# Will this change to a Trainium2 kernel pass its check?

The kernel runs 3 model parts in a row (falcon3, mt5d, qwen306) on the 8 cores of one Trainium2 chip. It is written with Tile and Bass and kept as a source tree under src/, which a build step joins into one file. The check builds it, runs it in the instruction-level simulator with the race detector on, and compares the outputs with a reference. The source before the change passes.

## The change

~~~diff
--- a/src/common/exchange.py
+++ b/src/common/exchange.py
@@ -49,6 +49,8 @@
     env.exchanges.open(name, dst)
 def gather(env, name, src):
     env.exchanges.send(name, src, "repeat", "R p f -> S p R f")
+def stack(env, name, src):
+    env.exchanges.send(name, src, "repeat", "R p f -> S (R p) f")
 def collect(env, name, src):
     env.exchanges.collect(name, src)
 def spread(env, name, src):
--- a/src/common/norm.py
+++ b/src/common/norm.py
@@ -18,20 +18,4 @@
 def column_sums(env, out, parts):
     for i, part in enumerate(parts):
         env.nc.tensor.matmul(out, lhsT=env.sb["ones"][:], rhs=part, start=i == 0, stop=i == len(parts) - 1)
-def apply_norm(env, out, xg, r, K, T):
-    env.nc.vector.tensor_tensor(out, xg, r.unsqueeze(1).to_broadcast([128, K, T]), ALU.mult)
-def begin_norm(env, x, gain, K, T, tmp):
-    nc = env.nc
-    nc.scalar.activation(tmp["sq"], x, mybir.ActivationFunctionType.Square)
-    nc.vector.tensor_tensor(tmp["xg"], x, gain.unsqueeze(2).to_broadcast([128, K, T]), ALU.mult)
-def norm(env, out, K, T, width, tmp, bank):
-    ps = env.ps.tile([128, T], F32, bank, "norm")
-    column_sums(env, ps[:], [tmp["sq"][:, k, :] for k in range(K)])
-    inv_rms(env, tmp["r"], ps[:], width)
-    yield cost(K, T), 0.6 + T / 600
-    cut = K // 2 if T > 64 else K
-    for lo, hi in ((0, cut), (cut, K)):
-        if lo < hi:
-            apply_norm(env, out[:, lo:hi, :], tmp["xg"][:, lo:hi, :], tmp["r"], hi - lo, T)
-    yield 0, 0.25 + cut * T / 900
 
--- a/src/mt5d/ffn.py
+++ b/src/mt5d/ffn.py
@@ -54,9 +54,9 @@
     nc.scalar.copy(sb[f"m_y1n_{s}"][:, 0:384], nat[:, 0:3, :].rearrange("p k n -> p (k n)"))
     nc.vector.tensor_copy(sb[f"m_y1n_{s}"][:, 384:768], nat[:, 3:6, :].rearrange("p k n -> p (k n)"))
     exchange.gather(env, f"m3_{s}", sb[f"m_y1n_{s}"][:])
-    env.weaver.signal(f"m3_{s}", 6.0)
+    env.weaver.signal(f"m3_{s}", 3.5)
     yield cost(6, 128), 0
     yield f"m3_{s}"
     rows = env.outs[1].rearrange("(r p) n -> p r n", r=8)
-    nc.sync.dma_start(out=rows, in_=sb[f"m_y1all_{s}"][:])
+    nc.scalar.dma_start(out=rows, in_=sb[f"m_y1all_{s}"][:])
 
--- a/src/qwen306/attention.py
+++ b/src/qwen306/attention.py
@@ -1,33 +1,34 @@
 from concourse import mybir
 from src.common import gains
 from src.common.arena import BF16, F32
-from src.common.norm import begin_norm, inv_rms, norm
+from src.common.norm import inv_rms, inverse
 from src.common.pe import cost, mm_group, transpose
 from src.common.softmax import softmax
 from src.qwen306 import config as c
 ALU = mybir.AluOpType
 ACT = mybir.ActivationFunctionType
-def normed(env, x, gain, bank):
-    tmp = {name: env.sb["q_" + name][:] for name in ("sq", "xg", "r")}
-    begin_norm(env, x, gains.of(env, gain), c.K, c.B, tmp)
-    yield 0, 0.4
-    yield from norm(env, env.sb["q_h"][:], c.K, c.B, c.D, tmp, bank)
+def inverse_rms(env, sums):
+    inverse(env, env.sb["q_r"][:], sums, env.sb["q_sq"], c.K, c.D)
 def project(env, bank):
     nc, sb = env.nc, env.sb
-    yield "loaded:q_wv"
+    yield "folded:q_wv"
     ps = env.ps.tile([128, 512], F32, bank, "qkv")
     for i, (w, at) in enumerate((("q_wq", 0), ("q_wq", 128), ("q_wk", 0))):
-        mm_group(nc, ps[:, i * 16 : i * 16 + 16], [(sb[w][:, k, at : at + 128], sb["q_h"][:, k, :]) for k in range(c.K)])
-    mm_group(nc, ps[0:16, 128:256], [(sb["q_h"][:, k, :], sb["q_wv"][:, k, :]) for k in range(c.K)])
-    nc.scalar.activation(sb["q_sq3"][:], ps[:, 0:48], ACT.Square)
+        mm_group(nc, ps[:, i * 16 : i * 16 + 16], [(sb[w][:, k, at : at + 128], sb["q_x"][:, k, :]) for k in range(c.K)])
+        if i == 0:
+            inverse_rms(env, ps[:, 256:272])
+    mm_group(nc, ps[0:16, 128:256], [(sb["q_x"][:, k, :], sb["q_wv"][:, k, :]) for k in range(c.K)])
+    s, row = sb["q_s"], sb["q_r"][:].unsqueeze(1).to_broadcast([128, 3, c.B])
+    nc.vector.tensor_tensor(s[:].rearrange("p (i b) -> p i b", i=3), ps[:, 0:48].rearrange("p (i b) -> p i b", i=3), row, ALU.mult)
+    nc.scalar.activation(sb["q_sq3"][:], s[:], ACT.Square)
     nc.vector.tensor_copy(sb["q_vn"][:], ps[0:16, 128:256])
-    yield cost(24, 16) + cost(8, 128), 0.4
+    yield cost(32, 16) + cost(8, 128), 0.5
     sums = env.ps.tile([128, 48], F32, bank + 1, "sums")
     nc.tensor.matmul(sums[:], lhsT=sb["ones32"][:], rhs=sb["q_sq3"][:], start=True, stop=True)
     r = sb["q_r3"]
     inv_rms(env, r[:], sums[:], c.HEAD)
     for name, cols in (("qwen306_g_qn", slice(0, 32)), ("qwen306_g_kn", slice(32, 48))):
-        nc.vector.scalar_tensor_tensor(sb["q_qk"][:, cols], ps[:, cols], gains.of(env, name), r[:, cols], ALU.mult, ALU.mult)
+        nc.vector.scalar_tensor_tensor(sb["q_qk"][:, cols], s[:, cols], gains.of(env, name), r[:, cols], ALU.mult, ALU.mult)
     yield 0.3, 1.2
     turned = env.ps.tile([128, 48], F32, bank, "turned")
     nc.tensor.matmul(turned[:], lhsT=sb["q_rope"][:], rhs=sb["q_qk"][:], start=True, stop=True)
@@ -50,6 +51,8 @@
     nc.tensor.matmul(new, lhsT=sb["q_maskT"][:], rhs=sb["ident"][0 : c.B, 0 : c.B], start=False, stop=True)
     yield 2.4, 0.2
     yield from softmax(env, [(sb["q_p"][:], s[:, 0 : c.COLS], sb["q_stat"][:])], c.COLS)
+    own = sb["q_p"][:, c.PAST : c.COLS]
+    nc.vector.tensor_tensor(own, own, sb["q_r"][:], ALU.mult)
     yield "loaded:q_v3"
     pt = env.ps.tile([128, 5, 128], BF16, bank, "pt")
     for k in range(5):
--- a/src/qwen306/blocks.py
+++ b/src/qwen306/blocks.py
@@ -1,45 +1,63 @@
 from concourse import mybir
 from src.common import exchange
-from src.common.arena import BF16, F32
+from src.common.arena import F32
 from src.common.exchange import sum8
 from src.common.gate import silu_gate
-from src.common.pe import cost, mm_group, transpose
+from src.common.pe import cost, mm_group
 from src.qwen306 import config as c
-from src.qwen306.attention import normed
+from src.qwen306.attention import inverse_rms
 ALU = mybir.AluOpType
-def shared_sum(env, i, out, w, x, tiles, residual, bank):
+ACT = mybir.ActivationFunctionType
+def out_projection(env, bank):
     nc, sb = env.nc, env.sb
+    yield "loaded:q_wo"
     y = env.ps.tile([128, c.K, c.B], F32, bank, "y")
     for d in range(c.K):
-        mm_group(nc, y[:, d, :], [(w(k, d), x[:, k, :]) for k in range(tiles)])
-    nc.vector.tensor_copy(sb[f"q_send{i}"][:], y[:])
-    exchange.gather(env, f"q{i}", sb[f"q_send{i}"][:].rearrange("p k b -> p (k b)"))
-    env.weaver.signal(f"q{i}", 4.0)
-    yield cost(c.K * tiles, c.B), 0
-    yield f"q{i}"
-    total = sum8(env, sb[f"q_recv{i}"], 128, c.K * c.B, bank + 1, "qsum")
-    nc.vector.tensor_tensor(out, total[:].rearrange("p (k b) -> p k b", k=c.K), residual, ALU.add)
-    yield 0.6, 0.3
+        mm_group(nc, y[:, d, :], [(sb["q_wo"][:, k, d * 128 : d * 128 + 128], sb["q_mix"][:, k, :]) for k in range(c.G)])
+    nc.vector.tensor_copy(sb["q_send0"][:], y[:])
+    exchange.gather(env, "q0", sb["q_send0"][:].rearrange("p k b -> p (k b)"))
+    env.weaver.signal("q0", 4.0)
+    yield cost(c.K * c.G, c.B), 0
+    yield "q0"
+    total = sum8(env, sb["q_recv0"], 128, c.K * c.B, bank + 1, "qsum")
+    nc.vector.tensor_tensor(sb["q_x1"][:], total[:].rearrange("p (k b) -> p k b", k=c.K), sb["q_x"][:], ALU.add)
+    nc.scalar.activation(sb["q_sq"][:], sb["q_x1"][:], ACT.Square)
+    nc.vector.tensor_copy(sb["q_h"][:], sb["q_x1"][:])
+    yield 0.6, 0.5
 def ffn(env, bank):
     nc, sb = env.nc, env.sb
-    yield from normed(env, sb["q_x1"][:], "qwen306_g_m", bank)
-    yield "loaded:q_wu1"
-    gu = env.ps.tile([128, 6, c.B], F32, bank + 1, "gu")
+    yield "folded:q_wu1"
+    gu = env.ps.tile([128, 7, c.B], F32, bank, "gu")
     for m in range(6):
         w, cols = ("q_wg", "q_wu")[m // 3], slice((m % 3) * 128, (m % 3) * 128 + 128)
         mm_group(nc, gu[:, m, :], [(sb[f"{w}{k // 4}"][:, k % 4, cols], sb["q_h"][:, k, :]) for k in range(c.K)])
-    yield cost(48, c.B), 0.2
-    yield from silu_gate(env, sb["q_hid"][:], gu[:, 0:3, :], gu[:, 3:6, :], sb["q_th"][:], 48)
-    yield "loaded:q_wd1"
-    def down(k, d):
-        return sb[f"q_wd{d // 4}"][:, k, d % 4 * 128 : d % 4 * 128 + 128]
-    yield from shared_sum(env, 1, sb["q_y2"][:], down, sb["q_hid"], c.KH, sb["q_x1"][:], bank)
+        if m == 0:
+            inverse_rms(env, gu[:, 6, :])
+    scaled = sb["q_gu"]
+    nc.vector.tensor_tensor(scaled[:], gu[:, 0:6, :], sb["q_r"][:].unsqueeze(1).to_broadcast([128, 6, c.B]), ALU.mult)
+    yield cost(56, c.B), 0.4
+    yield from silu_gate(env, sb["q_hid"][:], scaled[:, 0:3, :], scaled[:, 3:6, :], sb["q_th"][:], 48)
 def output(env, bank):
     nc, sb = env.nc, env.sb
-    ps = env.ps.tile([c.B, c.K, 128], BF16, bank, "out")
+    yield "loaded:q_wd1"
+    send = sb["q_send1"]
+    for i, copy in enumerate((nc.vector.tensor_copy, nc.scalar.copy)):
+        y = env.ps.tile([c.B, 512], F32, bank + i, "y")
+        mm_group(nc, y[:], [(sb["q_hid"][:, k, :], sb[f"q_wd{i}"][:, k, :]) for k in range(c.KH)])
+        copy(send[:, i * 512 : i * 512 + 512], y[:])
+    exchange.stack(env, "q1", send[:])
+    env.weaver.signal("q1", 4.0)
+    yield cost(6, 512), 0
+    totals = [env.ps.tile([c.B, 512], F32, bank + i, "total") for i in range(2)]
     for k in range(c.K):
-        transpose(env, ps[:, k, :], sb["q_y2"][:, k, :])
-    nc.vector.tensor_copy(sb["q_out"][:], ps[:].rearrange("p k n -> p (k n)"))
+        out = totals[k // 4][:, k % 4 * 128 : k % 4 * 128 + 128]
+        nc.tensor.matmul(out, lhsT=sb["q_h"][:, k, :], rhs=sb["ident"][:], start=True, stop=False, skip_group_check=True)
+    yield cost(8, 128), 0
+    yield "q1"
+    for i, copy in enumerate((nc.vector.tensor_copy, nc.scalar.copy)):
+        half = slice(i * 512, i * 512 + 512)
+        nc.tensor.matmul(totals[i][:], lhsT=sb["q_sum"][:], rhs=sb["q_recv1"][:, half], start=False, stop=True, skip_group_check=True)
+        copy(sb["q_out"][:, half], totals[i][:])
     nc.sync.dma_start(out=env.outs[2][:, :], in_=sb["q_out"][:])
     yield 0.6, 0
 
--- a/src/qwen306/cache.py
+++ b/src/qwen306/cache.py
@@ -14,6 +14,12 @@
         out=sb["q_maskT"][:], in_=sb["q_maskT"][:], pattern=[[-4, 4], [-1, 16], [0, 2]],
         compare_op=ALU.is_equal, fill=consts.OFF, base=0, channel_multiplier=1,
     )
+    nc.gpsimd.memset(sb["q_sum"][:], 0.0)
+    for r in range(8):
+        nc.gpsimd.affine_select(
+            out=sb["q_sum"][:], in_=sb["q_sum"][:], pattern=[[-1, c.B]], compare_op=ALU.not_equal, fill=1.0,
+            base=-c.B * r, channel_multiplier=1,
+        )
     nc.gpsimd.memset(sb["q_qb"][:], 0.0)
     nc.gpsimd.memset(sb["q_qf"][:], 0.0)
 def rope_matrix(env):
--- a/src/qwen306/plan.py
+++ b/src/qwen306/plan.py
@@ -21,9 +21,9 @@
         Buf("q_x", [128, c.K, c.B], BF16),
         Buf("q_h", [128, c.K, c.B], BF16),
         Buf("q_sq", [128, c.K, c.B], BF16),
-        Buf("q_xg", [128, c.K, c.B], F32),
         Buf("q_r", [128, c.B], F32),
         Buf("q_r3", [128, 48], F32),
+        Buf("q_s", [128, 48], F32),
         Buf("q_sq3", [128, 48], F32),
         Buf("q_qk", [128, 48], BF16),
         Buf("q_vn", [c.B, 128], BF16),
@@ -35,13 +35,16 @@
         Buf("q_pt", [128, 5, 128], BF16),
         Buf("q_mix", [128, c.G, c.B], BF16),
         Buf("q_x1", [128, c.K, c.B], F32),
+        Buf("q_gu", [128, 2 * c.KH, c.B], F32),
         Buf("q_th", [128, c.KH, c.B], F32),
         Buf("q_hid", [128, c.KH, c.B], BF16),
-        Buf("q_y2", [128, c.K, c.B], BF16),
+        Buf("q_send0", [128, c.K, c.B], BF16),
+        Buf("q_recv0", [128, 8, c.K * c.B], BF16),
+        Buf("q_sum", [128, c.B], BF16),
+        Buf("q_send1", [c.B, c.D], BF16),
+        Buf("q_recv1", [128, c.D], BF16),
         Buf("q_out", [c.B, c.D], BF16),
     ]
-    for i in range(2):
-        a += [Buf(f"q_send{i}", [128, c.K, c.B], BF16), Buf(f"q_recv{i}", [128, 8, c.K * c.B], BF16)]
     return w + a
 def loads(env):
     add, ins = env.stream.add, env.ins
--- a/src/qwen306/tasks.py
+++ b/src/qwen306/tasks.py
@@ -1,29 +1,33 @@
 from concourse import mybir
-from src.common import exchange
+from src.common import exchange, gains
 from src.common.exchange import sum8
+from src.common.norm import fold
 from src.qwen306 import attention, blocks
 from src.qwen306 import config as c
-ALU = mybir.AluOpType
+ACT = mybir.ActivationFunctionType
+def fold_gains(env):
+    for gain, k, weights in (("qwen306_g_a", 0, ("q_wq", "q_wk", "q_wv")), ("qwen306_g_m", 0, ("q_wg0", "q_wu0")), ("qwen306_g_m", 4, ("q_wg1", "q_wu1"))):
+        for w in weights:
+            yield f"loaded:{w}"
+            yield from fold(env, env.sb[w], gains.of(env, gain)[:, k:], c.K if w[-1] in "qkv" else 4)
+            env.weaver.signal(f"folded:{w}", 0.5)
 def take(env, bank):
     nc, sb = env.nc, env.sb
     total = sum8(env, sb["m_yall_s"], 128, 96, bank, "y1")[:].rearrange("p (k t) -> p k t", k=6)
     nc.vector.tensor_copy(sb["q_x"][:, 0:6, :], total)
-    nc.scalar.copy(sb["q_x"][:, 6:8, :], total[:, 0:2, :])
-    yield 0.5, 0.3
+    nc.vector.tensor_copy(sb["q_x"][:, 6:8, :], total[:, 0:2, :])
+    nc.scalar.activation(sb["q_sq"][:, 0:6, :], total, ACT.Square)
+    nc.scalar.activation(sb["q_sq"][:, 6:8, :], total[:, 0:2, :], ACT.Square)
+    yield 0.5, 0.4
 def chain(env, bank):
     yield "m2_s"
     yield from take(env, bank)
     exchange.open(env, "q0", "q_recv0")
-    yield from attention.normed(env, env.sb["q_x"][:], "qwen306_g_a", bank)
     yield from attention.project(env, bank)
     yield "keys"
     yield from attention.attend(env, bank)
     exchange.open(env, "q1", "q_recv1")
-    yield "loaded:q_wo"
-    sb = env.sb
-    def out_proj(k, d):
-        return sb["q_wo"][:, k, d * 128 : d * 128 + 128]
-    yield from blocks.shared_sum(env, 0, sb["q_x1"][:], out_proj, sb["q_mix"], c.G, sb["q_x"][:], bank)
+    yield from blocks.out_projection(env, bank)
     yield from blocks.ffn(env, bank)
     yield from blocks.output(env, bank)
 
--- a/src/schedule.py
+++ b/src/schedule.py
@@ -68,6 +68,7 @@
         ("down_a1", ffn.down_part(env, a, 1, lambda env: env.weaver.signal("shares_a"))),
         ("down_b1", ffn.down_part(env, b, 1, lambda env: env.weaver.signal("shares_b"))),
         ("loads", last_loads(env)),
+        ("fold2", q_tasks.fold_gains(env)),
         ("reduce_a", output.reduce(env, a, "m0_w", "m1_w")),
         ("qwen306", q_tasks.chain(env, 6)),
         ("memory", memory.task(env, 2)),
~~~

## Review

The change replaces the normalisation in qwen306 by folded gains and a late scale, adds exchange.stack with a partition-stacked receive buffer, and moves one output DMA to the scalar queue. How do exchange.py's open, send and collect place the remote data and count the semaphores?

~~~text
$ cat -n src/common/exchange.py | sed -n '1,80p'
1	from concourse import mybir
2	from concourse.replica_groups import get_cc_xor_peer_info
3	from src.common.arena import F32
4	GROUPS = [list(range(8))]
5	ARMS = 128
6	class Exchanges:
7	    def __init__(self, env, cc, declared):
8	        self.env, self.cc, self.declared, self.taken, self.live = env, cc, declared, 0, {}
9	    def sem(self):
10	        self.taken += 1
11	        return self.cc.sems[self.taken - 1]
12	    def open(self, name, dst):
13	        out, word = self.env.sb[dst][:], None
14	        if dst not in self.declared:
15	            word = self.sem()
16	            self.cc.shared_outs = (*self.cc.shared_outs, out)
17	            signal = self.cc.remote_sem_update_broadcast(word, release=[out])
18	            word = (word, signal.ins.remote_sem_inc())
19	        self.live[name] = (dst, word, self.sem())
20	    def send(self, name, src, how, pattern):
21	        dst, word, data = self.live.pop(name)
22	        self.env.lend(src)
23	        cc, out = self.cc, self.env.sb[dst][:]
24	        if word is not None:
25	            cc.wait_inc(*word, block_collective=True)
26	        inc = cc.remote_dma_broadcast_einops(out, src, remote_sem=data, **{how: pattern})
27	        cc.wait_inc(data, inc, acquire=[out])
28	    def collect(self, name, src):
29	        dst, word, data = self.live.pop(name)
30	        self.env.lend(src)
31	        cc, out, arrivals = self.cc, self.env.sb[dst][:], 0
32	        cc.wait_inc(*word, block_collective=True)
33	        self.env.nc.gpsimd.tensor_copy(out[:, 0], src)
34	        for rank in range(1, 8):
35	            arrivals += get_cc_xor_peer_info(rank, rank).peer_dma_mask.bit_count()
36	        for arm in self.env.tc.SwitchCoreId([mybir.EngineType.Pool], n=ARMS):
37	            rank = arm.logical % 8
38	            if rank == 0:
39	                cc.wait_inc(data, arrivals, acquire=[out])
40	            else:
41	                to = get_cc_xor_peer_info(arm.logical, rank)
42	                cc.remote_dma(
43	                    out[:, rank], src, remote_sem=data, pid=to.peer_pid, routing_id=to.peer_routing_id,
44	                    dma_engine_mask=to.peer_dma_mask,
45	                )
46	def open(env, name, dst, only_first=False):
47	    if only_first:
48	        env.nc.gpsimd.memset(env.sb[dst][:], 0.0)
49	    env.exchanges.open(name, dst)
50	def gather(env, name, src):
51	    env.exchanges.send(name, src, "repeat", "R p f -> S p R f")
52	def collect(env, name, src):
53	    env.exchanges.collect(name, src)
54	def spread(env, name, src):
55	    env.exchanges.send(name, src, "rearrange", "R p (S f) -> S p R f")
56	def sum8(env, recv, rows, cols, bank, name="sum"):
57	    ps = env.ps.tile([rows, cols], F32, bank, name)
58	    for r in range(8):
59	        env.nc.tensor.matmul(ps[:], lhsT=env.sb["ident"][0:rows, 0:rows], rhs=recv[:, r, :], start=r == 0, stop=r == 7)
60	    return ps
~~~

The lines show that open takes a data semaphore and, unless the destination is declared, a word before it; send calls wait_inc on the word, if there is one, with block_collective=True, and announces the data count with acquire=[out]. Stack uses the same send with one merged axis. How does src/common/norm.py define fold and inverse, and what tiles and shapes do they read and write?

~~~text
$ cat -n src/common/norm.py | sed -n '1,40p'
1	from concourse import mybir
2	from src.common.pe import cost
3	ALU = mybir.AluOpType
4	ACT = mybir.ActivationFunctionType
5	AX = mybir.AxisListType
6	F32 = mybir.dt.float32
7	def inv_rms(env, out, ssq, width):
8	    nc = env.nc
9	    nc.scalar.activation(out, ssq, ACT.Ln, bias=env.sb["eps"][:], scale=1.0 / width)
10	    nc.scalar.activation(out, out, ACT.Exp, scale=-0.5)
11	def fold(env, w, gain, K):
12	    for k in range(K):
13	        env.nc.gpsimd.tensor_scalar(w[:, k, :], w[:, k, :], gain[:, k : k + 1], None, ALU.mult)
14	        yield 0, 0.4
15	def inverse(env, r, sums, sq, K, width):
16	    column_sums(env, sums, [sq[:, k, :] for k in range(K)])
17	    inv_rms(env, r, sums, width)
18	def column_sums(env, out, parts):
19	    for i, part in enumerate(parts):
20	        env.nc.tensor.matmul(out, lhsT=env.sb["ones"][:], rhs=part, start=i == 0, stop=i == len(parts) - 1)
21	def apply_norm(env, out, xg, r, K, T):
22	    env.nc.vector.tensor_tensor(out, xg, r.unsqueeze(1).to_broadcast([128, K, T]), ALU.mult)
23	def begin_norm(env, x, gain, K, T, tmp):
24	    nc = env.nc
25	    nc.scalar.activation(tmp["sq"], x, mybir.ActivationFunctionType.Square)
26	    nc.vector.tensor_tensor(tmp["xg"], x, gain.unsqueeze(2).to_broadcast([128, K, T]), ALU.mult)
27	def norm(env, out, K, T, width, tmp, bank):
28	    ps = env.ps.tile([128, T], F32, bank, "norm")
29	    column_sums(env, ps[:], [tmp["sq"][:, k, :] for k in range(K)])
30	    inv_rms(env, tmp["r"], ps[:], width)
31	    yield cost(K, T), 0.6 + T / 600
32	    cut = K // 2 if T > 64 else K
33	    for lo, hi in ((0, cut), (cut, K)):
34	        if lo < hi:
35	            apply_norm(env, out[:, lo:hi, :], tmp["xg"][:, lo:hi, :], tmp["r"], hi - lo, T)
36	    yield 0, 0.25 + cut * T / 900
~~~

Fold scales weight slices in place on gpsimd, one per step, and inverse sums squares on the tensor engine and takes Ln and Exp on the scalar engine. How does src/qwen306/attention.py use the projected values after project, in particular the value rows, the cache score tile and the softmax columns that q_r will multiply?

~~~text
$ cat -n src/qwen306/attention.py | sed -n '8,80p'
8	ALU = mybir.AluOpType
9	ACT = mybir.ActivationFunctionType
10	def normed(env, x, gain, bank):
11	    tmp = {name: env.sb["q_" + name][:] for name in ("sq", "xg", "r")}
12	    begin_norm(env, x, gains.of(env, gain), c.K, c.B, tmp)
13	    yield 0, 0.4
14	    yield from norm(env, env.sb["q_h"][:], c.K, c.B, c.D, tmp, bank)
15	def project(env, bank):
16	    nc, sb = env.nc, env.sb
17	    yield "loaded:q_wv"
18	    ps = env.ps.tile([128, 512], F32, bank, "qkv")
19	    for i, (w, at) in enumerate((("q_wq", 0), ("q_wq", 128), ("q_wk", 0))):
20	        mm_group(nc, ps[:, i * 16 : i * 16 + 16], [(sb[w][:, k, at : at + 128], sb["q_h"][:, k, :]) for k in range(c.K)])
21	    mm_group(nc, ps[0:16, 128:256], [(sb["q_h"][:, k, :], sb["q_wv"][:, k, :]) for k in range(c.K)])
22	    nc.scalar.activation(sb["q_sq3"][:], ps[:, 0:48], ACT.Square)
23	    nc.vector.tensor_copy(sb["q_vn"][:], ps[0:16, 128:256])
24	    yield cost(24, 16) + cost(8, 128), 0.4
25	    sums = env.ps.tile([128, 48], F32, bank + 1, "sums")
26	    nc.tensor.matmul(sums[:], lhsT=sb["ones32"][:], rhs=sb["q_sq3"][:], start=True, stop=True)
27	    r = sb["q_r3"]
28	    inv_rms(env, r[:], sums[:], c.HEAD)
29	    for name, cols in (("qwen306_g_qn", slice(0, 32)), ("qwen306_g_kn", slice(32, 48))):
30	        nc.vector.scalar_tensor_tensor(sb["q_qk"][:, cols], ps[:, cols], gains.of(env, name), r[:, cols], ALU.mult, ALU.mult)
31	    yield 0.3, 1.2
32	    turned = env.ps.tile([128, 48], F32, bank, "turned")
33	    nc.tensor.matmul(turned[:], lhsT=sb["q_rope"][:], rhs=sb["q_qk"][:], start=True, stop=True)
34	    blocks = sb["q_qb"][:].rearrange("p (c b) n -> p c b n", b=4)
35	    q = turned[:, 0:32].rearrange("p (g c b) -> p c b g", g=2, c=4)
36	    for b in range(4):
37	        nc.vector.tensor_scalar(blocks[:, :, b, 2 * b : 2 * b + 2], q[:, :, b, :], c.SCALE, None, ALU.mult)
38	    nc.scalar.copy(sb["q_kx"][:], turned[:, 32:48])
39	    full = sb["q_qf"][:, :, 0:8].rearrange("p c (b g) -> p c b g", g=2)
40	    nc.scalar.activation(full, q, ACT.Copy, scale=c.SCALE)
41	    yield 0.2, 1.2
42	def attend(env, bank):
43	    nc, sb = env.nc, env.sb
44	    s = env.ps.tile([128, 1024], F32, bank, "s")
45	    for b in range(c.B):
46	        rows = slice(b // 4 * 32, b // 4 * 32 + 32)
47	        nc.tensor.matmul(s[rows, 0 : c.PAST], lhsT=sb["q_qb"][:, b, :], rhs=sb[f"q_kT{b // 8}"][:, b % 8, :], start=b % 4 == 0, stop=b % 4 == 3)
48	    new = s[:, c.PAST : c.COLS]
49	    nc.tensor.matmul(new, lhsT=sb["q_qf"][:].rearrange("p c n -> p (c n)"), rhs=sb["q_kx"][:], start=True, stop=False)
50	    nc.tensor.matmul(new, lhsT=sb["q_maskT"][:], rhs=sb["ident"][0 : c.B, 0 : c.B], start=False, stop=True)
51	    yield 2.4, 0.2
52	    yield from softmax(env, [(sb["q_p"][:], s[:, 0 : c.COLS], sb["q_stat"][:])], c.COLS)
53	    yield "loaded:q_v3"
54	    pt = env.ps.tile([128, 5, 128], BF16, bank, "pt")
55	    for k in range(5):
56	        n = 128 if k < 4 else c.B
57	        transpose(env, pt[0:n, k, :], sb["q_p"][:, k * 128 : k * 128 + n])
58	    nc.vector.tensor_copy(sb["q_pt"][:, 0:2, :], pt[:, 0:2, :])
59	    nc.scalar.copy(sb["q_pt"][:, 2:4, :], pt[:, 2:4, :])
60	    nc.vector.tensor_copy(sb["q_pt"][0 : c.B, 4, :], pt[0 : c.B, 4, :])
61	    yield 0.5, 0.5
62	    mix = env.ps.tile([128, 4, 16, 2], F32, bank + 1, "mix")
63	    nc.tensor.matmul(mix[:].rearrange("p c b g -> p (c b g)"), lhsT=sb["q_vn"][:], rhs=sb["q_pt"][0 : c.B, 4, :], start=True, stop=False)
64	    for b in range(c.B):
65	        at = b // 4 * 32 + b % 4 * 2
66	        for k in range(c.ST):
67	            last = b == c.B - 1 and k == c.ST - 1
68	            nc.tensor.matmul(mix[:, b // 4, b % 4, :], lhsT=sb[f"q_v{b // 4}"][:, b % 4, k, :], rhs=sb["q_pt"][:, k, at : at + 2], start=False, stop=last)
69	    nc.vector.tensor_copy(sb["q_mix"][:].rearrange("p g (c b) -> p c b g", c=4), mix[:, :, 0:4, :])
70	    yield 2.0, 0.3
~~~

Fold is written in place and inverse feeds q_r. Which buffers, sizes, lifetimes and loads does src/qwen306/plan.py declare for the q_ tiles, and in what order do the weights arrive?

~~~text
$ cat -n src/qwen306/plan.py | sed -n '1,80p'
1	from src.common.arena import BF16, F32, Buf
2	from src.qwen306 import config as c
3	def bufs():
4	    w = [
5	        Buf("q_kT0", [128, 8, c.PAST], BF16),
6	        Buf("q_kT1", [128, 8, c.PAST], BF16),
7	        Buf("q_wq", [128, c.K, 256], BF16),
8	        Buf("q_wk", [128, c.K, 128], BF16),
9	        Buf("q_wv", [128, c.K, 128], BF16),
10	        Buf("q_wo", [128, c.G, c.D], BF16),
11	    ]
12	    for i in range(4):
13	        w += [Buf(f"q_kn{i}", [128, 4, c.ST, 128], BF16), Buf(f"q_v{i}", [128, 4, c.ST, 128], BF16)]
14	    for i in range(2):
15	        w += [Buf(f"q_wg{i}", [128, 4, c.OWN_FFN], BF16), Buf(f"q_wu{i}", [128, 4, c.OWN_FFN], BF16)]
16	        w.append(Buf(f"q_wd{i}", [128, c.KH, c.D // 2], BF16))
17	    a = [
18	        Buf("q_rot", [128, 128], F32),
19	        Buf("q_rope", [128, 128], BF16),
20	        Buf("q_maskT", [c.B, 128], BF16),
21	        Buf("q_x", [128, c.K, c.B], BF16),
22	        Buf("q_h", [128, c.K, c.B], BF16),
23	        Buf("q_sq", [128, c.K, c.B], BF16),
24	        Buf("q_xg", [128, c.K, c.B], F32),
25	        Buf("q_r", [128, c.B], F32),
26	        Buf("q_r3", [128, 48], F32),
27	        Buf("q_sq3", [128, 48], F32),
28	        Buf("q_qk", [128, 48], BF16),
29	        Buf("q_vn", [c.B, 128], BF16),
30	        Buf("q_kx", [128, c.B], BF16),
31	        Buf("q_qb", [128, c.B, 32], BF16),
32	        Buf("q_qf", [128, 4, 32], BF16),
33	        Buf("q_stat", [128, 3], F32),
34	        Buf("q_p", [128, c.COLS], BF16),
35	        Buf("q_pt", [128, 5, 128], BF16),
36	        Buf("q_mix", [128, c.G, c.B], BF16),
37	        Buf("q_x1", [128, c.K, c.B], F32),
38	        Buf("q_th", [128, c.KH, c.B], F32),
39	        Buf("q_hid", [128, c.KH, c.B], BF16),
40	        Buf("q_y2", [128, c.K, c.B], BF16),
41	        Buf("q_out", [c.B, c.D], BF16),
42	    ]
43	    for i in range(2):
44	        a += [Buf(f"q_send{i}", [128, c.K, c.B], BF16), Buf(f"q_recv{i}", [128, 8, c.K * c.B], BF16)]
45	    return w + a
46	def loads(env):
47	    add, ins = env.stream.add, env.ins
48	    for i in range(4):
49	        add(f"q_kn{i}", cache(ins["qwen306_k_past"])[:, i * 4 : i * 4 + 4], "burst0")
50	    for buf, name in (("q_wq", "w_q"), ("q_wk", "w_k"), ("q_wv", "w_v")):
51	        add(buf, tiles(ins, name), "burst0")
52	    for i in range(4):
53	        add(f"q_v{i}", cache(ins["qwen306_v_past"])[:, i * 4 : i * 4 + 4], "burst1")
54	    add("q_wo", tiles(ins, "w_o"), "burst1")
55	    for i in range(2):
56	        add(f"q_wg{i}", tiles(ins, "w_gate")[:, i * 4 : i * 4 + 4, :], "burst2")
57	        add(f"q_wu{i}", tiles(ins, "w_up")[:, i * 4 : i * 4 + 4, :], "burst2")
58	    for i in range(2):
59	        add(f"q_wd{i}", tiles(ins, "w_down")[:, :, i * 512 : i * 512 + 512], "burst2")
60	def tiles(ins, name):
61	    return ins["qwen306_" + name].rearrange("(k p) n -> p k n", p=128)
62	def cache(past):
63	    return past.rearrange("b o (p s) e -> p (b o) s e", s=c.ST)
~~~

q_vn stays unscaled so the own-token weights in q_p carry q_r, and plan.py lists plain buffers without lifetimes. Hazards named so far: removed names still used, receive-buffer placement, the stack pattern, the fold order on gpsimd, PSUM accumulation groups. Where in src/ are these names, the arena and the declared set used?

~~~text
$ grep -rnE 'q_xg|q_y2|q_recv|q_sum|begin_norm|apply_norm|import.*norm|declared|lend|cc\.sems|n_sems|folded:|q_tasks|q_plan|fold\(|def (place|bufs|signal|lend)|affine_select|skip_group_check' src
src/schedule.py:11:from src.qwen306 import plan as q_plan
src/schedule.py:12:from src.qwen306 import tasks as q_tasks
src/schedule.py:16:    return consts.bufs() + gains.bufs() + f_plan.bufs() + m_plan.bufs() + q_plan.bufs()
src/schedule.py:51:    q_plan.loads(env)
src/schedule.py:72:        ("qwen306", q_tasks.chain(env, 6)),
src/qwen306/plan.py:3:def bufs():
src/qwen306/plan.py:24:        Buf("q_xg", [128, c.K, c.B], F32),
src/qwen306/plan.py:40:        Buf("q_y2", [128, c.K, c.B], BF16),
src/qwen306/plan.py:44:        a += [Buf(f"q_send{i}", [128, c.K, c.B], BF16), Buf(f"q_recv{i}", [128, 8, c.K * c.B], BF16)]
src/qwen306/attention.py:4:from src.common.norm import begin_norm, inv_rms, norm
src/qwen306/attention.py:12:    begin_norm(env, x, gains.of(env, gain), c.K, c.B, tmp)
src/qwen306/cache.py:11:    nc.gpsimd.affine_select(out=rot, in_=rot, pattern=[[-1, 128]], compare_op=ALU.not_equal, fill=1.0, base=64, channel_multiplier=1)
src/qwen306/cache.py:13:    nc.gpsimd.affine_select(
src/qwen306/blocks.py:8:from src.qwen306.attention import normed
src/qwen306/blocks.py:20:    total = sum8(env, sb[f"q_recv{i}"], 128, c.K * c.B, bank + 1, "qsum")
src/qwen306/blocks.py:36:    yield from shared_sum(env, 1, sb["q_y2"][:], down, sb["q_hid"], c.KH, sb["q_x1"][:], bank)
src/qwen306/blocks.py:41:        transpose(env, ps[:, k, :], sb["q_y2"][:, k, :])
src/qwen306/tasks.py:16:    exchange.open(env, "q0", "q_recv0")
src/qwen306/tasks.py:21:    exchange.open(env, "q1", "q_recv1")
src/common/norm.py:11:def fold(env, w, gain, K):
src/common/norm.py:21:def apply_norm(env, out, xg, r, K, T):
src/common/norm.py:23:def begin_norm(env, x, gain, K, T, tmp):
src/common/norm.py:35:            apply_norm(env, out[:, lo:hi, :], tmp["xg"][:, lo:hi, :], tmp["r"], hi - lo, T)
src/common/arena.py:29:def place(bufs, spans, clock, lent, loaded):
src/common/gains.py:9:def bufs():
src/common/weave.py:11:    def signal(self, name, delay=0.0):
src/common/consts.py:6:def bufs():
src/common/consts.py:17:    nc.gpsimd.affine_select(out=t, in_=t, pattern=[[-1, n]], compare_op=ALU.not_equal, fill=value, base=ahead, channel_multiplier=1)
src/common/consts.py:20:    nc.gpsimd.affine_select(out=t, in_=t, pattern=[[-1, cols]], compare_op=ALU.is_ge, fill=OFF, base=ahead, channel_multiplier=1)
src/common/env.py:18:    def lend(self, src):
src/common/env.py:29:    def play(self, cc, declared, play):
src/common/env.py:30:        self.exchanges = Exchanges(self, cc, declared)
src/common/env.py:33:def perform(tc, ins, outs, bufs, declared, play):
src/common/env.py:36:    for name in declared:
src/common/env.py:38:    said, sems = env.play(Blank(), declared, play)
src/common/env.py:44:        free = [env.sb[name][:] for name in declared]
src/common/env.py:46:            assert env.play(cc, declared, play) == (said, sems), "the schedule differs from its rehearsal"
src/common/exchange.py:7:    def __init__(self, env, cc, declared):
src/common/exchange.py:8:        self.env, self.cc, self.declared, self.taken, self.live = env, cc, declared, 0, {}
src/common/exchange.py:11:        return self.cc.sems[self.taken - 1]
(54 lines in all)
~~~

No other printed user needs the removed names, though 14 of the 54 lines were not shown. arena.py line 29 places buffers from spans, a clock and lent and loaded sets, and env.py line 38 rehearses the schedule first. How does place decide which buffers share bytes?

~~~text
$ cat -n src/common/arena.py | sed -n '1,80p'
1	from concourse import mybir
2	SBUF_BYTES = 207 * 1024
3	BANK = 2048
4	F32, BF16 = mybir.dt.float32, mybir.dt.bfloat16
5	WIDTH = {F32: 4, BF16: 2}
6	class Buf:
7	    def __init__(self, name, shape, dtype):
8	        self.name, self.shape, self.dtype = name, list(shape), dtype
9	        size = WIDTH[dtype]
10	        for n in shape[1:]:
11	            size *= n
12	        self.bytes = -(-size // 32) * 32
13	        self.offset = self.first = self.last = self.since = self.until = self.margin = None
14	def solve(bufs, slack=0.0):
15	    placed = []
16	    def apart(a, b):
17	        first, then = (a, b) if a.last < b.first else (b, a)
18	        margin = first.margin if first.margin > 5 else first.margin * slack
19	        return first.last < then.first and first.until + margin <= then.since
20	    for b in sorted(bufs, key=lambda b: (-b.bytes, b.first)):
21	        at = 0
22	        for o in sorted((o for o in placed if not apart(o, b)), key=lambda o: o.offset):
23	            if at + b.bytes <= o.offset:
24	                break
25	            at = max(at, o.offset + o.bytes)
26	        b.offset = at
27	        placed.append(b)
28	    return max(b.offset + b.bytes for b in placed)
29	def place(bufs, spans, clock, lent, loaded):
30	    used = [b for b in bufs if b.name in spans]
31	    for b in used:
32	        b.first, b.last = spans[b.name]
33	        b.since, b.until = clock[b.first], clock[b.last]
34	        b.margin = 12.0 if b.name in lent else 3.0
35	        if b.name in loaded:
36	            b.margin = 0.0
37	    for slack in (1.5, 1.0, 0.6, 0.3, 0.0):
38	        if solve(used, slack) <= SBUF_BYTES:
39	            return {b.name: b for b in used}
40	    raise AssertionError(f"SBUF plan needs {solve(used)} of {SBUF_BYTES} bytes")
41	class Arena:
42	    def __init__(self, pool, plan):
43	        self.pool, self.plan, self.tiles = pool, plan, {}
44	    def __getitem__(self, name):
45	        if name not in self.tiles:
46	            b = self.plan[name]
47	            self.tiles[name] = self.pool.tile(b.shape, b.dtype, name=name, offset=b.offset)
48	        return self.tiles[name]
49	class Banks:
50	    def __init__(self, pool):
51	        self.pool, self.count = pool, 0
52	    def tile(self, shape, dtype, bank, name="ps"):
53	        self.count += 1
54	        return self.pool.tile(list(shape), dtype, name=f"{name}_{self.count}", offset=bank * BANK)
~~~

What does env.py record in its rehearsal as spans, lent and loaded, and how does it turn them into tiles?

~~~text
$ cat -n src/common/env.py | sed -n '1,70p'
1	from concourse import bass
2	from src.common.arena import Arena, Banks, place
3	from src.common.exchange import GROUPS, Exchanges
4	from src.common.pipeline import Pipeline
5	from src.common.rehearsal import Blank, Machine, Recorder
6	from src.common.stream import Stream
7	from src.common.weave import Weaver
8	class Env:
9	    def __init__(self, tc, nc, ins, outs, sb, ps, sizes, order=None):
10	        self.tc, self.nc, self.ins, self.outs, self.sb, self.ps, self.sizes = tc, nc, ins, outs, sb, ps, sizes
11	        self.weaver = Weaver(self, order)
12	        self.stream = Stream(self)
13	        self.pipeline = Pipeline(self)
14	    def begin(self, step):
15	        self.sb.step = step
16	    def counts(self, step):
17	        return getattr(self.sb, "counts", {}).get(step, {})
18	    def lend(self, src):
19	        if isinstance(src, Blank):
20	            self.sb.lent.add(src.buffer)
21	    def ds(self, start, n):
22	        return start if isinstance(start, Blank) else bass.ds(start, n)
23	    def ranks(self):
24	        self.pid_dve = self.nc.vector.partition_id()
25	        self.half_dve = self.pid_dve % 2
26	        self.pid_pool = self.nc.gpsimd.partition_id()
27	    def rank_pe(self):
28	        self.half_pe = self.nc.tensor.partition_id() % 2
29	    def play(self, cc, declared, play):
30	        self.exchanges = Exchanges(self, cc, declared)
31	        play(self)
32	        return [said for _, _, said in self.weaver.log], self.exchanges.taken
33	def perform(tc, ins, outs, bufs, declared, play):
34	    recorder = Recorder(bufs)
35	    env = Env(Blank(), Machine(recorder, "nc"), Blank(), Blank(), recorder, Blank(), recorder.sizes)
36	    for name in declared:
37	        recorder[name]
38	    said, sems = env.play(Blank(), declared, play)
39	    clock = [0.0] + [at for at, _, _ in env.weaver.log]
40	    plan = place(bufs, recorder.spans, clock, recorder.lent, env.stream.loaded)
41	    with tc.tile_pool(name="arena", bufs=1) as sbuf, tc.psum_pool(name="banks", bufs=1) as psum:
42	        sizes, order = {name: b.bytes for name, b in plan.items()}, env.weaver.order
43	        env = Env(tc, tc.nc, ins, outs, Arena(sbuf, plan), Banks(psum), sizes, order)
44	        free = [env.sb[name][:] for name in declared]
45	        with tc.collective(replica_groups=GROUPS, shared_outs=free, sems=sems) as cc:
46	            assert env.play(cc, declared, play) == (said, sems), "the schedule differs from its rehearsal"
~~~

In which order does schedule.py run the tasks, on which PSUM bank does it start qwen306, and is fold2 placed among them?

~~~text
$ cat -n src/schedule.py | sed -n '10,89p'
10	from src.qwen306 import cache
11	from src.qwen306 import plan as q_plan
12	from src.qwen306 import tasks as q_tasks
13	URGENT = ("front", "project0", "hidden_a", "most", "rest", "short", "whole", "qwen306")
14	DECLARED = ("f_mixall0", "f_mixall1", "f_xall0", "f_xall1")
15	def all_bufs():
16	    return consts.bufs() + gains.bufs() + f_plan.bufs() + m_plan.bufs() + q_plan.bufs()
17	def early(env):
18	    for b in m.BLOCKS.values():
19	        prepare.mask(env, b)
20	    cache.prepare(env)
21	def first_block(env):
22	    yield "hidden_a"
23	    exchange.open(env, "first", "m_firstall")
24	    open_part(env, 0)
25	    def send(env):
26	        m_tasks.send_first(env)
27	        m_tasks.send_part(env, 0)
28	    yield from ffn.down_part(env, f.BLOCKS[0], 0, send)
29	def second_block(env):
30	    yield "hidden_a"
31	    open_part(env, 1)
32	    yield from ffn.down_part(env, f.BLOCKS[1], 0, lambda env: m_tasks.send_part(env, 1))
33	def open_part(env, i):
34	    name, _ = m.PARTS[i]
35	    exchange.open(env, name, f"m_{name}all")
36	    exchange.open(env, f"got:{name}", f"m_{name}got")
37	def keys(env):
38	    yield "sent:m0_s"
39	    yield "loaded:q_kn0"
40	    cache.rope_matrix(env)
41	    yield from cache.keys(env, 2)
42	def last_loads(env):
43	    yield "m2_s"
44	    yield "m1_w"
45	    env.stream.wait_for("m_mixall1_w")
46	    env.stream.open("burst2")
47	def play(env):
48	    m_plan.window_loads(env)
49	    f_plan.loads(env)
50	    m_plan.loads(env)
51	    q_plan.loads(env)
52	    a, b = f.BLOCKS
53	    env.weaver.run([
54	        ("front", f_tasks.front(env, early)),
55	        ("project0", f_tasks.project(env, 0)),
56	        ("hidden_a", ffn.hidden_part(env, a, 0)),
57	        ("project1", f_tasks.project(env, 1)),
58	        ("hidden_b", ffn.hidden_part(env, b, 0, grain=8)),
59	        ("hidden_a2", ffn.hidden_part(env, a, 1, grain=8)),
60	        ("hidden_b2", ffn.hidden_part(env, b, 1, grain=8)),
61	        ("fold", m_tasks.fold_gains(env)),
62	        ("down_a", first_block(env)),
63	        ("down_b", second_block(env)),
64	        ("most", m_tasks.add_part(env, 0, 5)),
65	        ("rest", m_tasks.add_part(env, 1, 5)),
66	        ("whole", m_tasks.block(env, m.BLOCKS["w"], (0, 3, 1))),
67	        ("short", m_tasks.short(env, (6, 7, 6))),
68	        ("down_a1", ffn.down_part(env, a, 1, lambda env: env.weaver.signal("shares_a"))),
69	        ("down_b1", ffn.down_part(env, b, 1, lambda env: env.weaver.signal("shares_b"))),
70	        ("loads", last_loads(env)),
71	        ("reduce_a", output.reduce(env, a, "m0_w", "m1_w")),
72	        ("qwen306", q_tasks.chain(env, 6)),
73	        ("memory", memory.task(env, 2)),
74	        ("keys", keys(env)),
75	        ("reduce_b", output.reduce(env, b, "m0_w", "m1_w")),
76	        ("store_a", output.store(env, a)),
77	        ("store_b", output.store(env, b)),
78	    ], URGENT, (18.0, 46.0))
79	def run(tc, ins, outs):
80	    with tc.manual_schedule():
81	        environment.perform(tc, ins, outs, all_bufs(), DECLARED, play)
~~~

place in arena.py keeps buffers apart through spans recorded in rehearsal, and schedule.py starts qwen306 on bank 6 with no fold2 yet. New code holds q_s and q_gu over a yield, and fold holds q_w tiles over several. Does rehearsal.py's Recorder extend a span on each use, or only on the env.sb lookup?

~~~text
$ cat -n src/common/rehearsal.py | sed -n '1,80p'
1	class Blank:
2	    def __init__(self, recorder=None, name=None):
3	        self.__dict__.update(recorder=recorder, buffer=name)
4	    def touch(self):
5	        if self.recorder:
6	            self.recorder.note(self.buffer)
7	    def __getattr__(self, name):
8	        return self
9	    def __call__(self, *args, **kwargs):
10	        touch([*args, *kwargs.values()])
11	        return self
12	    def __getitem__(self, key):
13	        return self
14	    def __iter__(self):
15	        return iter(())
16	    def __enter__(self):
17	        return self
18	    def __exit__(self, *args):
19	        return False
20	    def __mul__(self, other):
21	        return self
22	    __rmul__ = __add__ = __radd__ = __sub__ = __rsub__ = __mod__ = __mul__
23	class Engine(Blank):
24	    def __getattr__(self, name):
25	        return self if name == "wait_ge" else Instruction(self.recorder, self.buffer)
26	class Instruction(Blank):
27	    def touch(self):
28	        pass
29	    def __call__(self, *args, **kwargs):
30	        touch([*args, *kwargs.values()])
31	        self.recorder.count(self.buffer)
32	        return Blank()
33	class Machine(Blank):
34	    def __getattr__(self, name):
35	        return Engine(self.recorder, name) if name in ("vector", "scalar") else Blank()
36	def touch(things):
37	    for thing in things:
38	        if isinstance(thing, Blank):
39	            thing.touch()
40	        elif isinstance(thing, (list, tuple)):
41	            touch(thing)
42	class Recorder:
43	    def __init__(self, bufs):
44	        self.sizes = {b.name: b.bytes for b in bufs}
45	        assert len(self.sizes) == len(bufs), "two buffers of one name"
46	        self.step, self.spans, self.lent, self.counts = 0, {}, set(), {}
47	    def note(self, name):
48	        self.spans.setdefault(name, [self.step, self.step])[1] = self.step
49	    def count(self, engine):
50	        counts = self.counts.setdefault(self.step, {})
51	        counts[engine] = counts.get(engine, 0) + 1
52	    def __getitem__(self, name):
53	        self.sizes[name]
54	        self.note(name)
55	        return Blank(self, name)
~~~

Recorder notes a buffer on each call that receives it, so q_s, q_gu and the folded weights keep their spans; but it counts the calls on nc.vector and nc.scalar other than wait_ge, which the moved nc.scalar.dma_start joins. What does pipeline.py do with the counts?

~~~text
$ cat -n src/common/pipeline.py | sed -n '1,80p'
1	PAIRS = 4
2	class Pipeline:
3	    def __init__(self, env):
4	        self.env, self.count = env, 0
5	        self.ring = [[env.tc.alloc_semaphore(f"pipe{i}_{end}") for end in ("full", "empty")] for i in range(PAIRS)]
6	    def run(self, engine, psum, reads, writes, fill, empty):
7	        full, done = self.ring[self.count % PAIRS]
8	        self.count += 1
9	        with self.env.tc.tile_critical(done={(full, 1): list(reads), (done, 1): [psum, *writes]}):
10	            fill().then_inc(full, 1)
11	            engine.wait_ge(full, 1)
12	            empty().then_inc(done, 1)
~~~

pipeline.py has only its own semaphore ring and does not read the counts; their reader is not among those lines. The open core now: output sets start=True four times per PSUM bank before an accumulating matmul over 512 columns, and stack merges R and p. What does the library say of start, zero regions, group checks and the einops pattern?

~~~text
$ grep -rnE 'skip_group_check|zero.?region|pending.?zero|def remote_dma_broadcast_einops|accumulation group|accumulate_flag|has_written' lib/concourse
(library or docs, not printed)
~~~

The list shows no body for the einops pattern, so stack stays open; for PSUM it pointed to lib/concourse/kernels/einsum.py lines 600, 718 and 739, the first of which mentions written bits of a whole 2KB bank. Does a start=True matmul in a bank drop the written marks of the neighbouring column slices, so that a later start=False overwrites them?

~~~text
$ cat -n lib/concourse/kernels/einsum.py | sed -n '590,640p'
(library or docs, not printed)
~~~

The comment at einsum.py lines 598 to 605 points to yes: it has a start drop the written marks, though not the data, of the entire bank a slice lands in, and warns of overwritten neighbours for a slice that straddles banks. In output each bank gets four starts before one accumulation over 512 columns. Stack's pattern, the PSUM tiles of other tasks near banks 6 and 7, and unshown norm users remain open. Does the check report wrong values?

## Verdict

1. The change folds gains into the weights, moves q_r after the projections, stacks q1 across partitions and puts the residual into PSUM by identity matmuls.
2. Scaling: attention.py lines 45 to 63 keep the own-token columns apart; q_vn is unscaled, and own times q_r likely restores it. Closed as algebra.
3. Spans: q_s, q_gu and folded weights are held over yields. Recorder.note in rehearsal.py lines 4 to 11 and 47 to 48 extends the span on each use, so arena.py line 19 keeps tenants apart. Closed.
4. Receive buffer: exchange.py lines 14 to 18 release q_recv1 before peers may write, and lines 24 to 27 wait and acquire. Unchanged for stack. Whether the library accepts "S (R p) f" was not read; open, likely accepted.
5. fold2 on gpsimd, the scalar DMA and the shorter m3 signal: schedule.py line 80 uses a manual order, but weave.py, stream.py and ffn.py were not read. Open, weighed low. Other tasks' tiles in banks 6 and 7, and unshown users of the removed norm functions, are also open.
6. Heaviest: before, sum8 started once (exchange.py line 59) and the vector engine added the residual. Now output issues four start=True matmuls per bank, then start=False over 512 columns. By einsum.py lines 598 to 605 each start clears the bank's written marks. Only the last 128 columns keep theirs; the first 384 are overwritten, so the residual is lost in six of eight tiles. skip_group_check is set on both matmuls. Output 2 should come out wrong.

Forecast: wrong values.

## The check

~~~text
tile_stack_falcon3_mt5d_qwen306.py: 38 modules, 1818 lines
Relative error of output 0 in the simulator: 4.513e-03
Relative error of output 1 in the simulator: 7.306e-03
Relative error of output 2 in the simulator: 8.428e-01
E   AssertionError: relative error 8.427646e-01 > 2e-2 in output 2
E   assert 0.8427646489179325 < 0.02
1 failed
~~~

## Finding the cause

The check reports output 2 at relative error 0.8428 while outputs 0 and 1 stay within the limit, which fits the lost residual. Can a later slice in a bank be written with start=False on cleared marks, and how does einsum.py, around line 718, choose start and stop for packed slices?

~~~text
$ cat -n lib/concourse/kernels/einsum.py | sed -n '705,755p'
(library or docs, not printed)
~~~

Does the applied src/qwen306/blocks.py hold the output function as in the change, and on which line is the start flag?

~~~text
$ cat -n src/qwen306/blocks.py | sed -n '1,65p'
1	from concourse import mybir
2	from src.common import exchange
3	from src.common.arena import F32
4	from src.common.exchange import sum8
5	from src.common.gate import silu_gate
6	from src.common.pe import cost, mm_group
7	from src.qwen306 import config as c
8	from src.qwen306.attention import inverse_rms
9	ALU = mybir.AluOpType
10	ACT = mybir.ActivationFunctionType
11	def out_projection(env, bank):
12	    nc, sb = env.nc, env.sb
13	    yield "loaded:q_wo"
14	    y = env.ps.tile([128, c.K, c.B], F32, bank, "y")
15	    for d in range(c.K):
16	        mm_group(nc, y[:, d, :], [(sb["q_wo"][:, k, d * 128 : d * 128 + 128], sb["q_mix"][:, k, :]) for k in range(c.G)])
17	    nc.vector.tensor_copy(sb["q_send0"][:], y[:])
18	    exchange.gather(env, "q0", sb["q_send0"][:].rearrange("p k b -> p (k b)"))
19	    env.weaver.signal("q0", 4.0)
20	    yield cost(c.K * c.G, c.B), 0
21	    yield "q0"
22	    total = sum8(env, sb["q_recv0"], 128, c.K * c.B, bank + 1, "qsum")
23	    nc.vector.tensor_tensor(sb["q_x1"][:], total[:].rearrange("p (k b) -> p k b", k=c.K), sb["q_x"][:], ALU.add)
24	    nc.scalar.activation(sb["q_sq"][:], sb["q_x1"][:], ACT.Square)
25	    nc.vector.tensor_copy(sb["q_h"][:], sb["q_x1"][:])
26	    yield 0.6, 0.5
27	def ffn(env, bank):
28	    nc, sb = env.nc, env.sb
29	    yield "folded:q_wu1"
30	    gu = env.ps.tile([128, 7, c.B], F32, bank, "gu")
31	    for m in range(6):
32	        w, cols = ("q_wg", "q_wu")[m // 3], slice((m % 3) * 128, (m % 3) * 128 + 128)
33	        mm_group(nc, gu[:, m, :], [(sb[f"{w}{k // 4}"][:, k % 4, cols], sb["q_h"][:, k, :]) for k in range(c.K)])
34	        if m == 0:
35	            inverse_rms(env, gu[:, 6, :])
36	    scaled = sb["q_gu"]
37	    nc.vector.tensor_tensor(scaled[:], gu[:, 0:6, :], sb["q_r"][:].unsqueeze(1).to_broadcast([128, 6, c.B]), ALU.mult)
38	    yield cost(56, c.B), 0.4
39	    yield from silu_gate(env, sb["q_hid"][:], scaled[:, 0:3, :], scaled[:, 3:6, :], sb["q_th"][:], 48)
40	def output(env, bank):
41	    nc, sb = env.nc, env.sb
42	    yield "loaded:q_wd1"
43	    send = sb["q_send1"]
44	    for i, copy in enumerate((nc.vector.tensor_copy, nc.scalar.copy)):
45	        y = env.ps.tile([c.B, 512], F32, bank + i, "y")
46	        mm_group(nc, y[:], [(sb["q_hid"][:, k, :], sb[f"q_wd{i}"][:, k, :]) for k in range(c.KH)])
47	        copy(send[:, i * 512 : i * 512 + 512], y[:])
48	    exchange.stack(env, "q1", send[:])
49	    env.weaver.signal("q1", 4.0)
50	    yield cost(6, 512), 0
51	    totals = [env.ps.tile([c.B, 512], F32, bank + i, "total") for i in range(2)]
52	    for k in range(c.K):
53	        out = totals[k // 4][:, k % 4 * 128 : k % 4 * 128 + 128]
54	        nc.tensor.matmul(out, lhsT=sb["q_h"][:, k, :], rhs=sb["ident"][:], start=True, stop=False, skip_group_check=True)
55	    yield cost(8, 128), 0
56	    yield "q1"
57	    for i, copy in enumerate((nc.vector.tensor_copy, nc.scalar.copy)):
58	        half = slice(i * 512, i * 512 + 512)
59	        nc.tensor.matmul(totals[i][:], lhsT=sb["q_sum"][:], rhs=sb["q_recv1"][:, half], start=False, stop=True, skip_group_check=True)
60	        copy(sb["q_out"][:, half], totals[i][:])
61	    nc.sync.dma_start(out=env.outs[2][:, :], in_=sb["q_out"][:])
62	    yield 0.6, 0
~~~

einsum.py line 731 sets start where ki_flat and bank_i are both 0, so the later slices of a bank write with start False, and in blocks.py the start flag is on line 54. The identity matmuls can follow that rule without moving behind the q1 wait. Does output 2 fall below the limit when line 54 starts once per bank?

The message names output 2 at relative error 0.8428. In blocks.py, line 54 puts the residual into each of the two total banks by four identity matmuls, one per 128 columns, all with start=True. By einsum.py lines 599 to 601 a start clears the written marks of the whole 2KB bank, so the second, third and fourth matmul each drop the marks of the slices before them. Line 59 then adds the received shares over all 512 columns with start=False: where the mark is gone it overwrites. Only k=3 and k=7 keep their residual; the other six tiles of q_h are lost. The change's line 54 set this off; before, sum8 used one start and the vector engine added the residual. skip_group_check was set on both matmuls.

~~~diff
--- a/src/qwen306/blocks.py
+++ b/src/qwen306/blocks.py
@@ -51,7 +51,7 @@
     totals = [env.ps.tile([c.B, 512], F32, bank + i, "total") for i in range(2)]
     for k in range(c.K):
         out = totals[k // 4][:, k % 4 * 128 : k % 4 * 128 + 128]
-        nc.tensor.matmul(out, lhsT=sb["q_h"][:, k, :], rhs=sb["ident"][:], start=True, stop=False, skip_group_check=True)
+        nc.tensor.matmul(out, lhsT=sb["q_h"][:, k, :], rhs=sb["ident"][:], start=k % 4 == 0, stop=False, skip_group_check=True)
     yield cost(8, 128), 0
     yield "q1"
     for i, copy in enumerate((nc.vector.tensor_copy, nc.scalar.copy)):
~~~

The check likely passes: k=0 and k=4 clear their bank once, the other slices write onto cleared marks, and line 59 then accumulates on all 512 columns. Output 2 should fall below 0.02, likely near 0.005 to 0.01, with outputs 0 and 1 unchanged.

~~~text
tile_stack_falcon3_mt5d_qwen306.py: 38 modules, 1818 lines
Relative error of output 0 in the simulator: 4.513e-03
Relative error of output 1 in the simulator: 7.306e-03
Relative error of output 2 in the simulator: 7.388e-03
1 passed
~~~

## Why

In output of src/qwen306/blocks.py, line 54 of the changed source put q_h into each total tile by four identity matmuls of 128 columns, all with start=True; line 59 then adds the product of q_sum and q_recv1 over all 512 columns with start=False. By docs/trainium-docs/memories/02-psum.md, start=True clears the written marks, not the data, of the 2 KiB bank holding its output, in the 32-partition quadrants it touches; with the group check skipped, a later start=False matmul overwrites where a mark is clear. The four slices share bank and rows, so the first three lost the residual. Changing that flag alone to start=k % 4 == 0 took output 2 from 8.428e-01 to 7.388e-03; no run printed which columns were wrong.

To carry away: four starts on slices of one bank, same rows, before a start=False matmul across them failed; one start, on the first slice, held.

Read before the verdict: src/common/exchange.py:1-80, src/common/norm.py:1-40, src/qwen306/attention.py:8-80, src/qwen306/plan.py:1-80, src/common/arena.py:1-80, src/common/env.py:1-70, src/schedule.py:10-89, src/common/rehearsal.py:1-80, src/common/pipeline.py:1-80, lib/concourse/kernels/einsum.py:590-640.
